# Will this change to a Trainium2 kernel pass its check?

The kernel runs 3 model parts in a row (ditxl, bertb, codegen350) on the 8 cores of one Trainium2 chip. It is written with Tile and Bass and kept as a source tree under src/, which a build step joins into one file. The check builds it, runs it in the instruction-level simulator with the race detector on, and compares the outputs with a reference. The source before the change passes.

## The change

~~~diff
--- a/src/bertb/ff.py
+++ b/src/bertb/ff.py
@@ -51,8 +51,6 @@
         dve.tensor_tensor(t.b_r[:, f, :], out, t.b_x1b[:, f, :], ALU.add).then_inc(s.bd_dve, 1)
 def ln(k):
     t, s = k.t, k.s
-    k.pe.wait_ge(s.ck_act, 6)
-    k.pe.wait_ge(s.ck_dve, 6)
     m = Norm(t.b_r[:], t.b_rb[:], t.b_c[:], t.b_sq[:], t.b_rstd[:], t.b_t[:], t.eps5[:], c.D, STATS, (s.bd_pe, s.bd_dve, s.bd_act), {"pe": 2, "dve": 1, "act": 0})
     norm(k, m, 2, t.b_y[:], t.b_cols[:, c.G_M : c.G_M + 6], t.b_cols[:, c.B_M : c.B_M + 6])
 
--- a/src/bertb/heads.py
+++ b/src/bertb/heads.py
@@ -3,7 +3,7 @@
 from src.bertb import qkv
 from src.ditxl.config import NT as N
 BASE = dict(pe=4 * N + 2, max=2 * N, row=2, exp=2 * N, pv=2, mix=4)
-def run(k):
+def run(k, before, fill):
     t, s, pe = k.t, k.s, k.pe
     a = attn.Heads(c.NT, c.E, c.AUG, c.SCALE, qkv.BANKS, (6, 7), (t.b_qT0, t.b_qT1), (t.b_kT0, t.b_kT1), t.b_vA, t.b_pT, t.b_nmax, t.b_rec, t.b_mix, BASE)
     pe.wait_ge(s.bq_act, 2)
@@ -13,6 +13,7 @@
             qkv.turn_v(k)
             pe.wait_ge(s.bq_act, 4)
         attn.s_tile(k, a, 0, i), attn.maximum(k, a, 0, i)
+    before()
     pe.wait_ge(s.up_act, 10)
-    attn.second_half(k, a)
+    attn.second_half(k, a, fill)
 
--- a/src/bertb/oproj.py
+++ b/src/bertb/oproj.py
@@ -16,7 +16,6 @@
     t, s, pe, dve = k.t, k.s, k.pe, k.dve
     ps = k.bank(TURN, dt=BF)[:, : c.KC * c.L].rearrange("p (f l) -> p f l", l=c.L)
     pe.wait_ge(s.x_bmix, exchange.RECV)
-    pe.wait_ge(s.ro_act, 2)
     for f in range(c.KC):
         last = pe.transpose(ps[:, f, :], t.b_mr[:, f, :], t.ident[: c.L, : c.L])
     last.then_inc(s.bo_pe, 1)
--- a/src/codegen350/keys.py
+++ b/src/codegen350/keys.py
@@ -8,23 +8,28 @@
 def key_t(k, b):
     v, i = tile(k, b)
     return v[:, i, :, :].rearrange("p h e -> p (h e)")
-def turn(k, g, bank):
-    s, pe, engine = k.s, k.pe, (k.act, k.dve)[g % 2]
-    first = c.GROUP * g
+ORDER = (6, 7, 8, 9, 10, 11, 0, 1, 2, 3, 4, 5)
+BANKS = (0, 6, 7)
+def turn(k, r):
+    s, pe, engine = k.s, k.pe, (k.act, k.dve)[r % 2]
+    first = c.GROUP * ORDER[r]
     v, i = tile(k, first)
     if i == 0:
         n = c.KEYS[first // c.PIECE]
         pe.wait_ge(k.ring[n % RING], 16 * (n // RING + 1))
-    if g >= 3:
-        pe.wait_ge((s.ck_act, s.ck_dve)[(g - 3) % 2], (g - 3) // 2 + 1)
-    ps = k.bank(bank, dt=BF)
+    if r >= 3:
+        pe.wait_ge((s.ck_act, s.ck_dve)[(r - 3) % 2], (r - 3) // 2 + 1)
+    ps = k.bank(BANKS[r % 3], dt=BF)
     for b in range(c.GROUP):
         last = pe.transpose(ps[:, 128 * b : 128 * b + 128], v[:, i + b, :, :].rearrange("p h e -> p (h e)"), k.t.ident[:])
     last.then_inc(s.ck_pe, 1)
-    engine.wait_ge(s.ck_pe, g + 1)
+    engine.wait_ge(s.ck_pe, r + 1)
     out, src = v[:, i : i + c.GROUP, :, :].rearrange("p b h e -> p b (h e)"), ps.rearrange("p (b n) -> p b n", n=128)
     if engine is k.act:
         engine.copy(out, src).then_inc(s.ck_act, 1)
     else:
         engine.tensor_copy(out, src).then_inc(s.ck_dve, 1)
+def turned(k, engine, n):
+    engine.wait_ge(k.s.ck_act, n // 2)
+    engine.wait_ge(k.s.ck_dve, n // 2)
 
--- a/src/codegen350/qkv.py
+++ b/src/codegen350/qkv.py
@@ -3,7 +3,6 @@
 from src.common.norm_t import Norm, affine, center, mean_pe, scaled, variance
 from src.common.stream import RING
 from src.codegen350 import config as c
-from src.codegen350.rot import ROT
 BANKS = {"q": 0, "k": 4, "v": 5, "qr": 1, "kr": 2}
 STATS = (6, 7)
 def hand_over(k):
@@ -39,8 +38,6 @@
         dve.wait_ge(s.cq_pe, i + 1)
         dve.tensor_copy(out[:], k.bank(BANKS[n])[:, : c.B]).then_inc(s.cq_dve, 1)
         pe.wait_ge(s.cq_dve, 2 + i)
-        if i == 0:
-            pe.wait_ge(s.cr_dve, ROT)
         pe.matmul(k.bank(BANKS[n + "r"])[:, : c.B], t.c_rot[:], out[:], start=True, stop=True).then_inc(s.cq_pe, 1)
     act.wait_ge(s.cq_pe, 3)
     act.copy(t.c_v[:], k.bank(BANKS["v"])[:, : c.B]).then_inc(s.cq_act, 1)
--- a/src/common/attn.py
+++ b/src/common/attn.py
@@ -82,15 +82,18 @@
     dve.reciprocal(a.rec[:], o[:, :, a.e : a.e + 1]).then_inc(s.at_mix, 1)
     dve.wait_ge(s.at_mix, a.b["mix"] + 2 * h + 1)
     dve.tensor_mul(a.mix[:, :, a.e * h : a.e * h + a.e], o[:, :, : a.e], a.rec[:].to_broadcast([128, n, a.e])).then_inc(s.at_mix, 1)
-def second_half(k, a):
-    n = a.n
+def second_half(k, a, fill=()):
+    n, fill = a.n, iter(fill)
+    more = lambda: next(fill, lambda: None)()
     row(k, a, 0)
     empty_row(k, a, 0, k.act)
     for i in range(n):
         s_tile(k, a, 1, i)
         maximum(k, a, 1, i)
+        more()
         t_tile(k, a, 0, i)
         exp(k, a, 0, i)
+        more()
         if i:
             pv(k, a, 0, i - 1)
     row(k, a, 1)
@@ -100,6 +103,7 @@
     for i in range(n):
         t_tile(k, a, 1, i)
         exp(k, a, 1, i)
+        more()
         if i:
             pv(k, a, 1, i - 1)
     pv(k, a, 1, n - 1)
--- a/src/common/kernel.py
+++ b/src/common/kernel.py
@@ -5,13 +5,13 @@
 BF, F32 = mybir.dt.bfloat16, mybir.dt.float32
 ALU, ACT, AX = mybir.AluOpType, mybir.ActivationFunctionType, mybir.AxisListType
 class Kernel:
-    def __init__(self, tc, ins, outs, sems, plan, slab, psum):
+    def __init__(self, tc, ins, outs, sems, plan, psum):
         nc = tc.nc
         self.tc, self.nc, self.ins, self.outs = tc, nc, ins, outs
         self.pe, self.act, self.dve, self.pool, self.sp = nc.tensor, nc.scalar, nc.vector, nc.gpsimd, nc.sync
         self.s = SimpleNamespace(**{n: tc.alloc_semaphore(n) for n in sems})
         self.t = place_all(nc, plan)
-        self.slab, self.psum = slab, psum
+        self.psum = psum
         self.ring = [getattr(self.s, n) for n in STREAM]
     def bank(self, b, n=1, dt=F32):
         v = self.psum[:, b * BANK : (b + n) * BANK]
--- a/src/common/sems.py
+++ b/src/common/sems.py
@@ -11,5 +11,5 @@
 CODEGEN350 = (
     "rows_c cr_pe cr_dve ck_pe ck_act ck_dve x_hand_c cl_pe cl_dve cl_act cq_pe cq_dve cq_act cs_pe cs_dve cs_act cf_pe cf_act cf_dve x_part x_out"
 ).split()
-NAMES = ["su_pool", "su_dve", "sent", "sent_ff", "sent0", "own0", "at_pe", "at_max", "at_row", "at_exp", "at_pv", "at_mix", *DITXL, *BERTB, *CODEGEN350, *STREAM]
+NAMES = ["su_pool", "su_dve", "end", "sent", "sent_ff", "sent0", "own0", "at_pe", "at_max", "at_row", "at_exp", "at_pv", "at_mix", *DITXL, *BERTB, *CODEGEN350, *STREAM]
 
--- a/src/ditxl/ln1.py
+++ b/src/ditxl/ln1.py
@@ -13,20 +13,20 @@
 def turn(k, j):
     t, s, pe = k.t, k.s, k.pe
     pe.wait_ge(s.ln_nm, j + 1)
-    if j >= 3:
-        pe.wait_ge(s.ln_ev, j - 2)
-        pe.wait_ge(s.ln_evd, j - 2)
-    slot, xh = k.bank(2 * (j % 3), 2, BF), t.d_xh[:, j % 3, :].rearrange("n (p f) -> n p f", f=c.KC)
+    if j >= 2:
+        pe.wait_ge(s.ln_ev, j - 1)
+        pe.wait_ge(s.ln_evd, j - 1)
+    slot, xh = k.bank(3 * (j % 2), 3), t.d_xh[:, j % 3, :].rearrange("n (p f) -> n p f", f=c.KC)
     for f in range(c.KC):
-        at = 128 * f if f < 5 else 1024 + 128 * (f - 5)
-        last = pe.transpose(slot[:, at : at + 128], xh[:, :, f], t.ident[:])
+        last = pe.matmul(slot[:, 128 * f : 128 * f + 128], xh[:, :, f], t.ident[:], start=True, stop=True)
     last.then_inc(s.ln_tp, 1)
 def empty(k, j):
     t, s, act, dve = k.t, k.s, k.act, k.dve
-    slot = k.bank(2 * (j % 3), 2, BF)
+    slot = k.bank(3 * (j % 2), 3)[:, : 128 * c.KC].rearrange("p (f n) -> p f n", n=128)
     out = t.d_xT[:, :, 128 * j : 128 * j + 128]
     act.wait_ge(s.ln_tp, j + 1)
-    act.copy(out[:, 0:5, :], slot[:, 0:640].rearrange("p (f n) -> p f n", n=128)).then_inc(s.ln_ev, 1)
+    act.copy(out[:, 0:4, :], slot[:, 0:4, :])
+    act.copy(out[:, 8, :], slot[:, 8, :]).then_inc(s.ln_ev, 1)
     dve.wait_ge(s.ln_tp, j + 1)
-    dve.tensor_copy(out[:, 5:9, :], slot[:, 1024:1536].rearrange("p (f n) -> p f n", n=128)).then_inc(s.ln_evd, 1)
+    dve.tensor_copy(out[:, 4:8, :], slot[:, 4:8, :]).then_inc(s.ln_evd, 1)
 
--- a/src/main.py
+++ b/src/main.py
@@ -1,7 +1,7 @@
 from concourse import mybir
 from src.common.kernel import Kernel
 from src.common.sems import NAMES
-from src.plan import PLAN, SLAB
+from src.plan import PLAN
 from src.schedule import program
 ALL = ("core_a", "core_b", "hbm")
 def input_shard_spec():
@@ -22,7 +22,7 @@
     return spec
 def tile_stack_ditxl_bertb_codegen350_kernel(tc, ins, outs):
     nc = tc.nc
-    with nc.sbuf_tensor("slab", [128, SLAB // 2], mybir.dt.bfloat16) as slab, nc.psum_tensor("banks", [128, 4096], mybir.dt.float32) as psum:
-        k = Kernel(tc, ins, outs, NAMES, PLAN, slab, psum)
+    with nc.psum_tensor("banks", [128, 4096], mybir.dt.float32) as psum:
+        k = Kernel(tc, ins, outs, NAMES, PLAN, psum)
         program(k)
 
--- a/src/plan.py
+++ b/src/plan.py
@@ -32,9 +32,10 @@
 K3, end = c.key(k3_at, 3, "oproj")
 PLAN = CONST + D_COLS + B_COLS + C_CONSTS + EARLY + D_FF + B_FF + C_VALUES + C_WEIGHTS + MIDDLE + B_OVER_WO + B_OVER_FF
 PLAN += C_WO + ROWS + B_ACTS + B_FIRST + C_ACTS + K0 + K1 + K2 + K3
-SLAB = END - BASE
-FREE = SLAB - end
+FREE = END - BASE - end
 assert values_end <= b_ff_at and k0_end <= MIDDLE_AT and weights_end <= k0_at and over_wo_end <= ff_at and wo_end <= ROWS_AT
 assert c_acts_end <= k2_at and acts_end <= FIRST_AT, (c_acts_end - k2_at, acts_end - FIRST_AT)
 assert FREE >= 0, FREE
+BEFORE = ("c_row", "c_cs", "c_one", "c_csc", "c_swap")
+LAST = {n for n, *_ in C_CONSTS + C_VALUES + C_WEIGHTS + C_WO + C_ACTS + K0 + K1 + K2 + K3 if n not in BEFORE} | {"ident", "ones", "eps5", "b_cols"}
 
--- a/src/schedule.py
+++ b/src/schedule.py
@@ -8,9 +8,10 @@
 from src.codegen350 import keys, rot, scores
 from src.codegen350 import load as cload
 from src.codegen350 import qkv as cqkv
+from src import stream_order as stream
+from src.plan import LAST
 from src.common import exchange, setup
 from src.ditxl import columns, down, heads, ln1, load, mod, oproj, out, own, qkv, stats, up
-from src.stream_order import stream
 BF = mybir.dt.bfloat16
 def start(k):
     k.act.preload_act_table_set("exp_and_others")
@@ -53,32 +54,41 @@
     down.total(k, 0, 1), bqkv.hand_over(k, 1)
     up.up(k, 1, 0)
     down.total(k, 0, 2)
+    up.up(k, 1, 1)
 def bertb(k):
     bqkv.fixed(k)
     boproj.residual(k)
     bqkv.products(k), bqkv.empty(k)
-    up.up(k, 1, 1), up.up(k, 1, 2)
-    bheads.run(k)
+    bheads.run(k, lambda: up.up(k, 1, 2), [lambda m=m: down.down(k, 1, m, m + 1) for m in range(9)])
     boproj.send_mix(k, 8)
+    k.pe.wait_ge(k.s.at_mix, 8)
+    for r in range(4):
+        keys.turn(k, r)
     rot.ranks(k), rot.masks(k)
-    down.down(k, 1, 0, 9)
-    out.rows(k, 0)
+    keys.turned(k, k.pe, 4)
     boproj.project(k), boproj.ln(k)
     down.residual(k, 1)
     for p in range(3):
         down.total(k, 1, p)
-    out.rows(k, 1)
+    out.rows(k, 0), out.rows(k, 1)
     ff.up(k), ff.residual(k)
-    rot.rotation(k, 0)
-    k.pe.wait_ge(k.s.cr_dve, 22)
-    for g in range(keys.GROUPS):
-        keys.turn(k, g, (0, 6, 7)[g % 3])
-    ff.down(k), ff.ln(k)
+    for r in range(4, 8):
+        keys.turn(k, r)
+    ff.down(k)
+    keys.turned(k, k.pe, 8)
+    ff.ln(k)
     cqkv.hand_over(k)
     bout.rows(k)
+    rot.rotation(k, 1)
+    k.pe.wait_ge(k.s.br_act, 1)
+    k.pe.wait_ge(k.s.bd_act, 5)
+    for r in range(8, 12):
+        keys.turn(k, r)
 def codegen350(k):
     cqkv.zero(k)
+    keys.turned(k, k.pe, 12)
     cqkv.ln(k)
+    k.pe.wait_ge(k.s.cr_dve, rot.ROT)
     cqkv.products(k)
     scores.scores(k), scores.maximum(k)
     cff.up(k)
@@ -87,21 +97,26 @@
     scores.values(k)
     cff.share(k), cff.finish(k)
 def program(k):
-    tc, nc = k.tc, k.nc
+    tc, nc, s, t = k.tc, k.nc, k.s, k.t
     k.y0, k.y1 = nc.dram_tensor("y0_rows", [768, 1152], BF), nc.dram_tensor("y1_rows", [384, 768], BF)
-    with tc.tile_critical(name="layers"):
-        stream(k)
+    def store(*pairs):
+        for arm in tc.SwitchCoreId([mybir.EngineType.SP], n=128):
+            if arm.logical % 8 == 0:
+                for out, src in pairs:
+                    nc.sync.dma_start(out, src)
+    with tc.tile_critical(name="ditxl_bertb"):
+        stream.before_codegen(k)
         start(k)
         ditxl(k)
         bertb(k)
+        exchange.wait_rank0(k, k.sp, [s.x_y0_0, s.x_y0_1], 2)
+    store((k.outs[0][:, :], k.y0[:, :]))
+    with tc.tile_critical(name="codegen350", done={(s.end, 1): [v[:] for n, v in vars(t).items() if n in LAST] + [k.psum[:]]}):
+        stream.in_codegen(k)
         codegen350(k)
-        k.dve.wait_ge(k.s.x_out, exchange.RECV)
-        k.pool.wait_ge(k.s.sent, 17 * exchange.SENT)
-        k.pool.wait_ge(k.s.sent_ff, 6 * exchange.SENT)
-        exchange.wait_rank0(k, k.sp, [k.s.x_y0_0, k.s.x_y0_1, k.s.x_y1_0], 3)
-    for arm in tc.SwitchCoreId([mybir.EngineType.SP], n=128):
-        if arm.logical % 8 == 0:
-            nc.sync.dma_start(k.outs[0][:, :], k.y0[:, :])
-            nc.sync.dma_start(k.outs[1][:, :], k.y1[:, :])
-            nc.sync.dma_start(k.outs[2].rearrange("t (r f) -> t r f", r=8), k.t.c_y[:])
+        exchange.wait_rank0(k, k.sp, [s.x_y1_0], 3)
+        k.pool.wait_ge(s.x_out, exchange.RECV)
+        k.pool.wait_ge(s.sent, 17 * exchange.SENT)
+        k.pool.memset(t.c_nm[:], 0.0).then_inc(s.end, 1)
+    store((k.outs[1][:, :], k.y1[:, :]), (k.outs[2].rearrange("t (r f) -> t r f", r=8), t.c_y[:]))
 
--- a/src/stream_order.py
+++ b/src/stream_order.py
@@ -2,7 +2,7 @@
 from src.codegen350 import load as g
 from src.common.exchange import RECV
 from src.ditxl import load as d
-def stream(k):
+def before_codegen(k):
     s, wait = k.s, k.sp.wait_ge
     d.first(k)
     d.second(k)
@@ -25,6 +25,8 @@
     wait(s.sent_ff, 96)
     g.qkv(k)
     g.values(k, 0), g.values(k, 1)
+def in_codegen(k):
+    s, wait = k.s, k.sp.wait_ge
     wait(s.x_hand_c, RECV)
     g.values(k, 2), g.values(k, 3)
     wait(s.bu_pe, 3)
~~~

## Review

The diff splits one critical section in two and moves key turns, down.down and waits inside src/schedule.py. Which calls stand ahead of and behind the moved ones in the present order?

~~~text
$ cat -n src/schedule.py | sed -n '1,80p'
1	from concourse import mybir
2	from src.bertb import ff, qkv as bqkv
3	from src.bertb import heads as bheads
4	from src.bertb import load as bload
5	from src.bertb import oproj as boproj
6	from src.bertb import out as bout
7	from src.codegen350 import ff as cff
8	from src.codegen350 import keys, rot, scores
9	from src.codegen350 import load as cload
10	from src.codegen350 import qkv as cqkv
11	from src.common import exchange, setup
12	from src.ditxl import columns, down, heads, ln1, load, mod, oproj, out, own, qkv, stats, up
13	from src.stream_order import stream
14	BF = mybir.dt.bfloat16
15	def start(k):
16	    k.act.preload_act_table_set("exp_and_others")
17	    setup.constants(k)
18	    qkv.fixed(k)
19	    load.rows(k)
20	    bload.rows(k)
21	    cload.rows(k)
22	    stats.own(k, 6)
23	    mod.silu(k, 7)
24	    k.act.preload_act_table_set("natural_log_exp_and_others")
25	    mod.first(k, 7)
26	    columns.columns(k, 4)
27	    columns.second_biases(k)
28	    stats.columns(k, 6)
29	    for j in range(7):
30	        if j < 6:
31	            ln1.scale(k, j), ln1.turn(k, j)
32	        if j:
33	            ln1.empty(k, j - 1)
34	        if j == 2:
35	            mod.first_total(k, 7)
36	    mod.apply_first(k)
37	def ditxl(k):
38	    heads.run(k)
39	    mod.second_total(k, 0)
40	    oproj.send_mix(k)
41	    own.own_rows(k, 2)
42	    bqkv.columns(k, 6)
43	    for u in range(2):
44	        oproj.project(k, u)
45	        oproj.ln2(k, u)
46	        oproj.send_h2(k, u)
47	    for p in range(3):
48	        up.up(k, 0, p)
49	    down.residual(k, 0)
50	    down.down(k, 0, 0, 7)
51	    down.total(k, 0, 0), bqkv.hand_over(k, 0)
52	    down.down(k, 0, 7, 9)
53	    down.total(k, 0, 1), bqkv.hand_over(k, 1)
54	    up.up(k, 1, 0)
55	    down.total(k, 0, 2)
56	def bertb(k):
57	    bqkv.fixed(k)
58	    boproj.residual(k)
59	    bqkv.products(k), bqkv.empty(k)
60	    up.up(k, 1, 1), up.up(k, 1, 2)
61	    bheads.run(k)
62	    boproj.send_mix(k, 8)
63	    rot.ranks(k), rot.masks(k)
64	    down.down(k, 1, 0, 9)
65	    out.rows(k, 0)
66	    boproj.project(k), boproj.ln(k)
67	    down.residual(k, 1)
68	    for p in range(3):
69	        down.total(k, 1, p)
70	    out.rows(k, 1)
71	    ff.up(k), ff.residual(k)
72	    rot.rotation(k, 0)
73	    k.pe.wait_ge(k.s.cr_dve, 22)
74	    for g in range(keys.GROUPS):
75	        keys.turn(k, g, (0, 6, 7)[g % 3])
76	    ff.down(k), ff.ln(k)
77	    cqkv.hand_over(k)
78	    bout.rows(k)
79	def codegen350(k):
80	    cqkv.zero(k)
~~~

Lines 43-78 show the old order: down.down ran whole at line 64, and the key turns followed rot.rotation(k, 0) and a wait for cr_dve 22. The read stopped at line 80, but the diff prints the old closing waits. The diff now calls exchange.wait_rank0 twice and drops the sent_ff wait. How do src/common/exchange.py's counts and wait_rank0 work?

~~~text
$ cat -n src/common/exchange.py | sed -n '1,70p'
1	from concourse.replica_groups import CoreAddress, get_dma_mask_from_physical, logical_to_physical_core_id
2	RECV = 16
3	SENT = 16
4	TO0 = 4
5	def gather(k, every, mine, sem, pattern):
6	    k.pool.remote_dma_broadcast_einops(every, mine, sem, k.s.sent, repeat=pattern)
7	def scatter(k, every, mine, sem, pattern, sent=None):
8	    k.pool.remote_dma_broadcast_einops(every, mine, sem, sent or k.s.sent, rearrange=pattern)
9	def to_rank0(k, dst_of, src, sem):
10	    for arm in k.pool.switch_core_id(n=128):
11	        rank = arm.logical % 8
12	        if rank == 0:
13	            k.pool.dma_start(dst_of(0), src).then_inc(k.s.own0, 16)
14	            continue
15	        here = logical_to_physical_core_id(arm.logical)
16	        there = logical_to_physical_core_id(arm.logical - rank)
17	        mask, engines = get_dma_mask_from_physical(here, there), 0
18	        for bit in range(16):
19	            if mask >> bit & 1 and bin(engines).count("1") < TO0:
20	                engines |= 1 << bit
21	        peer = CoreAddress.from_physical(there)
22	        k.pool.remote_dma(dst_of(rank), src, sem, k.s.sent0, peer.pnc, peer.rid, engines)
23	def wait_rank0(k, engine, sems, sends):
24	    for arm in engine.switch_core_id(n=128):
25	        if arm.logical % 8:
26	            engine.wait_ge(k.s.sent0, sends * TO0)
27	            continue
28	        engine.wait_ge(k.s.own0, 16 * sends)
29	        for sem in sems:
30	            engine.wait_ge(sem, 7 * TO0)
~~~

Lines 9-30 show wait_rank0 waits own0 for 16 times sends on rank 0 and sent0 for 4 times sends elsewhere, then each arrival semaphore on rank 0. The diff splits it into sends 2 and 3. A first hazard is that a third send could meet the count for two. What does src/bertb/out.py, which schedule.py line 78 calls, send, and after which wait?

~~~text
$ cat -n src/bertb/out.py | sed -n '1,40p'
1	from src.common import exchange
2	from src.common.kernel import BF
3	from src.bertb import config as c
4	BANK = 0
5	def rows(k):
6	    t, s, pe, act = k.t, k.s, k.pe, k.act
7	    pe.wait_ge(s.bd_dve, 11)
8	    ps = k.bank(BANK, dt=BF)[: c.L, : c.D]
9	    for f in range(c.KC):
10	        last = pe.transpose(ps[:, 128 * f : 128 * f + 128], t.b_y[:, f, :], t.ident[:])
11	    last.then_inc(s.br_pe, 1)
12	    act.wait_ge(s.br_pe, 1)
13	    act.copy(t.b_out[:], ps).then_inc(s.br_act, 1)
14	    k.pool.wait_ge(s.br_act, 1)
15	    exchange.to_rank0(k, lambda r: k.y1[c.L * r : c.L * (r + 1), :], t.b_out[:], s.x_y1_0)
~~~

For the other two sends, schedule.py calls out.rows from src/ditxl. Does src/ditxl/out.py order its sends by any wait on own0 or sent0, so that a third send follows the completion of the first two?

~~~text
$ cat -n src/ditxl/out.py | sed -n '1,40p'
1	from src.common import exchange
2	from src.common.kernel import BF
3	from src.ditxl import config as c
4	BANKS = ((0, 4), (1, 2))
5	def rows(k, u):
6	    t, s, pe, act = k.t, k.s, k.pe, k.act
7	    pe.wait_ge(s.rd_dve, 10 * u + 10)
8	    for i, (b, f0, n) in enumerate(((BANKS[u][0], 0, 5), (BANKS[u][1], 5, 4))):
9	        ps = k.bank(b, dt=BF)[: c.L, :]
10	        for f in range(n):
11	            last = pe.transpose(ps[:, 128 * f : 128 * f + 128], t.d_y[:, u, f0 + f, :], t.ident[:])
12	        last.then_inc(s.ro_pe, 1)
13	        act.wait_ge(s.ro_pe, 2 * u + i + 1)
14	        act.copy(t.d_out[:, u, 128 * f0 : 128 * (f0 + n)], ps[:, : 128 * n]).then_inc(s.ro_act, 1)
15	    h = c.HALVES[u]
16	    k.pool.wait_ge(s.ro_act, 2 * u + 2)
17	    exchange.to_rank0(k, lambda r: k.y0[384 * h + c.L * r : 384 * h + c.L * (r + 1), :], t.d_out[:, u, :], (s.x_y0_0, s.x_y0_1)[u])
~~~

Both files send from k.pool with no own0 or sent0 wait among their lines: bertb/out.py line 14 waits br_act, ditxl/out.py line 16 waits ro_act. The first hazard is thus open on own0 and sent0. Do other lines of src/ touch own0, sent0 or sent_ff and would they order the third send?

~~~text
$ grep -rnE 'own0|sent0|sent_ff|wait_rank0|to_rank0|\bsent\b|pool\.wait_ge' src
src/ditxl/down.py:16:            dve.wait_ge(s.sent_ff, 3 * exchange.SENT)
src/ditxl/down.py:30:            k.pool.wait_ge(s.dn_dve, 9 * u + m + 1)
src/ditxl/down.py:32:            exchange.scatter(k, t.d_pr[:, u, :, f, :], t.d_part[:, :, f, :], getattr(s, f"x_ff_{u}{p}"), "R p S m l -> S p R m l", s.sent_ff)
src/ditxl/stats.py:21:    k.pool.wait_ge(s.sd_dve, 3)
src/ditxl/mod.py:38:    k.pool.wait_ge(s.md_dve, dve_at + 2)
src/ditxl/out.py:16:    k.pool.wait_ge(s.ro_act, 2 * u + 2)
src/ditxl/out.py:17:    exchange.to_rank0(k, lambda r: k.y0[384 * h + c.L * r : 384 * h + c.L * (r + 1), :], t.d_out[:, u, :], (s.x_y0_0, s.x_y0_1)[u])
src/ditxl/oproj.py:12:    k.pool.wait_ge(s.at_mix, 4)
src/ditxl/oproj.py:51:        k.pool.wait_ge(s.op_dve, DVE * u + 6 + 3 * p + 3)
src/schedule.py:99:        k.pool.wait_ge(k.s.sent, 17 * exchange.SENT)
src/schedule.py:100:        k.pool.wait_ge(k.s.sent_ff, 6 * exchange.SENT)
src/schedule.py:101:        exchange.wait_rank0(k, k.sp, [k.s.x_y0_0, k.s.x_y0_1, k.s.x_y1_0], 3)
src/common/setup.py:7:    pool.wait_ge(s.su_pool, 3)
src/common/setup.py:9:    pool.wait_ge(s.su_pool, 4)
src/common/exchange.py:6:    k.pool.remote_dma_broadcast_einops(every, mine, sem, k.s.sent, repeat=pattern)
src/common/exchange.py:7:def scatter(k, every, mine, sem, pattern, sent=None):
src/common/exchange.py:8:    k.pool.remote_dma_broadcast_einops(every, mine, sem, sent or k.s.sent, rearrange=pattern)
src/common/exchange.py:9:def to_rank0(k, dst_of, src, sem):
src/common/exchange.py:13:            k.pool.dma_start(dst_of(0), src).then_inc(k.s.own0, 16)
src/common/exchange.py:22:        k.pool.remote_dma(dst_of(rank), src, sem, k.s.sent0, peer.pnc, peer.rid, engines)
src/common/exchange.py:23:def wait_rank0(k, engine, sems, sends):
src/common/exchange.py:26:            engine.wait_ge(k.s.sent0, sends * TO0)
src/common/exchange.py:28:        engine.wait_ge(k.s.own0, 16 * sends)
src/common/sems.py:14:NAMES = ["su_pool", "su_dve", "sent", "sent_ff", "sent0", "own0", "at_pe", "at_max", "at_row", "at_exp", "at_pv", "at_mix", *DITXL, *BERTB, *CODEGEN350, *STREAM]
src/stream_order.py:25:    wait(s.sent_ff, 96)
src/bertb/qkv.py:28:    k.pool.wait_ge(s.rd_dve, 1 + 3 * p + 3)
src/bertb/out.py:14:    k.pool.wait_ge(s.br_act, 1)
src/bertb/out.py:15:    exchange.to_rank0(k, lambda r: k.y1[c.L * r : c.L * (r + 1), :], t.b_out[:], s.x_y1_0)
src/bertb/oproj.py:13:    k.pool.wait_ge(k.s.at_mix, at_mix)
src/codegen350/ff.py:47:    pool.wait_ge(s.cf_act, 5)
src/codegen350/ff.py:48:    pool.wait_ge(s.cf_dve, 1)
src/codegen350/ff.py:57:    pool.wait_ge(s.cf_dve, 2)
src/codegen350/qkv.py:10:    k.pool.wait_ge(k.s.bd_dve, 11)
~~~

The rule of the race detector decides whether a wait that a later, unordered increment could meet is reported. Which pages state how increments and waits on one semaphore must be ordered?

~~~text
$ grep -rnE '[Ss]emaphore.{0,40}[Rr]ac|[Rr]ace.{0,60}[Ss]emaphore|SemaphoreRace|semaphore_race' docs
(library or docs, not printed)
~~~

The complete list in src/ shows own0 and sent0 are raised in exchange.py lines 13 and 22 and waited for in lines 26 and 28; no pool wait on either exists. Stream_order.py line 25 waits for sent_ff 96. The docs grep gave no rule for ordered increments. Where in lib/concourse is the race detector's rule on semaphores stated?

~~~text
$ grep -rnE '[Ss]emaphore.{0,60}[Rr]ac(e|y)|[Rr]ac(e|y).{0,60}[Ss]em|detect_race|race_detect' lib/concourse
(library or docs, not printed)
~~~

The grep pointed to lib/concourse/race_detector.pyi line 42, where the SemaphoreRace class is declared. Does the text of that file say when a wait on a count races with an increment?

~~~text
$ cat -n lib/concourse/race_detector.pyi | sed -n '1,80p'
(library or docs, not printed)
~~~

The other open side is how far SP is ordered ahead of the pool queue: src/stream_order.py line 25 waits sent_ff 96 before its last loads. What does SP wait for before wait_rank0, and could anything there or on its semaphores hold back the third send?

~~~text
$ cat -n src/stream_order.py | sed -n '1,50p'
1	from src.bertb import load as b
2	from src.codegen350 import load as g
3	from src.common.exchange import RECV
4	from src.ditxl import load as d
5	def stream(k):
6	    s, wait = k.s, k.sp.wait_ge
7	    d.first(k)
8	    d.second(k)
9	    b.first(k)
10	    b.up(k, 0)
11	    wait(s.x_mix0, RECV)
12	    wait(s.at_pv, 2)
13	    b.up(k, 1), b.up(k, 2)
14	    wait(s.x_h2_02, RECV)
15	    b.up(k, 3), b.down(k, 0)
16	    wait(s.x_hand1, RECV)
17	    wait(s.op_pe, 10)
18	    b.down(k, 1), b.down(k, 2), g.keys(k, 2), g.keys(k, 3), g.keys(k, 0)
19	    wait(s.x_bmix, RECV)
20	    wait(s.up_pe, 10)
21	    wait(s.dn_pe, 18)
22	    b.down(k, 3)
23	    g.keys(k, 1), g.out(k)
24	    wait(s.rd_pe, 6)
25	    wait(s.sent_ff, 96)
26	    g.qkv(k)
27	    g.values(k, 0), g.values(k, 1)
28	    wait(s.x_hand_c, RECV)
29	    g.values(k, 2), g.values(k, 3)
30	    wait(s.bu_pe, 3)
31	    g.ff(k)
~~~

Race_detector.pyi line 42 only declares the class; it states no rule. Stream_order.py lines 6-27 are waits and loads on SP; the diff puts wait_rank0 after line 27, and they raise none of the semaphores that pool waits for in the listed out.py lines. Does docs/trainium-docs/programming-models state when an increment beside a threshold wait is a race?

~~~text
$ grep -rnE '(increment|`then_inc`|inc).{0,120}(race|unordered|not ordered|other increment|another|any order|partial|out of order).{0,80}|wait_ge.{0,100}(race|ordered|exact|sum|mix)' docs/trainium-docs/programming-models
(library or docs, not printed)
~~~

A second hazard comes from the diff: down.down of half 1 now runs in nine pieces inside second_half, while attention holds banks 6 and 7 for its output. Which banks does src/ditxl/down.py use, and which waits guard them and the sends that down.down makes?

~~~text
$ cat -n src/ditxl/down.py | sed -n '1,60p'
1	from src.common import exchange
2	from src.common.kernel import ALU
3	from src.common.stream import RING
4	from src.ditxl import config as c
5	BANKS = ((0, 4, 5), (1, 2, 3))
6	SUM_BANKS = ((0, 4, 5), (1, 2, 3))
7	def down(k, u, first, last_chunk):
8	    t, s, pe, dve = k.t, k.s, k.pe, k.dve
9	    if first == 0:
10	        if u == 0:
11	            for i in (c.WDN, c.WDN + 1):
12	                pe.wait_ge(k.ring[i % RING], 16 * (i // RING + 1))
13	            pe.wait_ge(s.op_act, 12)
14	        else:
15	            pe.wait_ge(s.up_act, 10)
16	            dve.wait_ge(s.sent_ff, 3 * exchange.SENT)
17	    for m in range(first, last_chunk):
18	        if m >= 3:
19	            pe.wait_ge(s.dn_dve, 9 * u + m - 2)
20	        ps = k.bank(BANKS[u][m % 3])[:, :384]
21	        for j, n in enumerate(c.CHUNKS):
22	            if m == 0:
23	                pe.wait_ge(s.up_act, 5 * u + j + 1)
24	            mm = pe.matmul(ps, t.d_wdn[:n, j, 128 * m : 128 * m + 128], t.d_hid[:n, j, :], start=j == 0, stop=j == 4)
25	        mm.then_inc(s.dn_pe, 1)
26	        dve.wait_ge(s.dn_pe, 9 * u + m + 1)
27	        dve.tensor_copy(t.d_part[:, :, m, :], ps.rearrange("p (s l) -> p s l", s=8)).then_inc(s.dn_dve, 1)
28	        if m % 3 == 2:
29	            p = m // 3
30	            k.pool.wait_ge(s.dn_dve, 9 * u + m + 1)
31	            f = slice(m - 2, m + 1)
32	            exchange.scatter(k, t.d_pr[:, u, :, f, :], t.d_part[:, :, f, :], getattr(s, f"x_ff_{u}{p}"), "R p S m l -> S p R m l", s.sent_ff)
33	def residual(k, u):
34	    t, dve = k.t, k.dve
35	    dve.tensor_tensor(t.d_r[:, u], t.d_r[:, u], t.d_mbd[:].unsqueeze(2).to_broadcast([128, c.KC, c.L]), ALU.add).then_inc(k.s.rd_dve, 1)
36	def total(k, u, p):
37	    t, s, pe, dve = k.t, k.s, k.pe, k.dve
38	    ps = k.bank(SUM_BANKS[u][p])[:, : 3 * c.L]
39	    f = slice(3 * p, 3 * p + 3)
40	    pe.wait_ge(getattr(s, f"x_ff_{u}{p}"), exchange.RECV)
41	    pe.wait_ge(s.dn_dve, 9 * u + 7 + p)
42	    for r in range(8):
43	        mm = pe.matmul(ps, t.ident[:], t.d_pr[:, u, r, f, :], start=r == 0, stop=r == 7)
44	    mm.then_inc(s.rd_pe, 1)
45	    dve.wait_ge(s.rd_pe, 3 * u + p + 1)
46	    if p == 0:
47	        dve.wait_ge(s.rd_dve, 10 * u + 1)
48	    for m in range(3):
49	        j = 3 * p + m
50	        dve.scalar_tensor_tensor(t.d_y[:, u, j, :], ps[:, c.L * m : c.L * m + c.L], t.d_mod[:, 3, j : j + 1], t.d_r[:, u, j, :], ALU.mult, ALU.add).then_inc(s.rd_dve, 1)
~~~

Down.py lines 5 and 20 put half 1 in banks 1, 2, 3; line 19 guards reuse by dn_dve, and line 32 raises sent_ff, neither own0 nor sent0. The docs grep printed no rule on unordered increments. Which banks does the code under src/bertb name beside banks 1 to 3?

~~~text
$ grep -rnE 'BANKS? =|BANKS\b.*=|TURN =|STATS =|k\.bank\(' src/bertb
src/bertb/ff.py:5:UP, DOWN, STATS = (1, 2, 3), (4, 5), (6, 7)
src/bertb/ff.py:12:        out = k.bank(UP[q])[:, : PER * c.L]
src/bertb/ff.py:40:            out = k.bank(DOWN[f // 3])[:, c.L * (f % 3) : c.L * (f % 3) + c.L]
src/bertb/ff.py:50:        out = k.bank(DOWN[g])[:, : 3 * c.L].rearrange("p (f l) -> p f l", l=c.L)
src/bertb/qkv.py:6:BANKS = (0, 4, 5)
src/bertb/qkv.py:12:    ps = k.bank(bank, dt=BF)[:, : c.ROWS]
src/bertb/qkv.py:39:            ps = k.bank(BANKS[i])[:, : c.T]
src/bertb/qkv.py:48:    ps = [k.bank(b)[:, : c.T] for b in BANKS]
src/bertb/qkv.py:64:    ps = k.bank(BANKS[2], dt=BF)[:, : c.T]
src/bertb/out.py:4:BANK = 0
src/bertb/out.py:8:    ps = k.bank(BANK, dt=BF)[: c.L, : c.D]
src/bertb/oproj.py:6:TURN, GROUP, STATS = 0, (4, 5), (6, 7)
src/bertb/oproj.py:17:    ps = k.bank(TURN, dt=BF)[:, : c.KC * c.L].rearrange("p (f l) -> p f l", l=c.L)
src/bertb/oproj.py:28:        out = k.bank(GROUP[g])[:, : 3 * c.L]
~~~

The result shows BERT q, k, v and attention naming banks 0, 4, 5 (qkv.py line 6) with 6, 7 from the diff's heads.py, so the down pieces in banks 1 to 3 share none of these. Bank users of the key turns were not all read. Does the check report the split wait on own0 and sent0?

## Verdict

1. The change closes block ditxl_bertb with wait_rank0 for 2 sends; before, the one such wait came last, for all 3.
2. to_rank0 (exchange.py 13, 22) raises own0 by 16 on rank 0 and sent0 on the other ranks; wait_rank0 (26, 28) waits 4 * sends and 16 * sends. The grep over src/ shows no other user of either.
3. The three sends are ditxl/out.py 17, for u 0 and 1, and bertb/out.py 15. All stand in the first block. Just ahead of them Pool waits for ro_act 2 and 4, then br_act 1; the grep shows no Pool wait on own0 or sent0, and nothing read makes the third send follow the SP wait.
4. Hence own0 >= 32, or sent0 >= 8, can be met with increments of the third send while an earlier one is unfinished. The old total, 48 or 12, could be met in one way. On rank 0 x_y0_0 and x_y0_1 cover only the peers' rows, not its own. This weighs most: likely a semaphore race.
5. Down pieces in attention: banks 1, 2, 3 (down.py 5) against 0, 4, 5 (bertb/qkv.py 6) and 6, 7 (heads.py in the diff); no bank is shared.
6. An SP wait for sent_ff 96 remains at stream_order.py 25.
7. Still open, weighed lower: key turns in banks 0, 6, 7 around oproj, norm and out; the wide ln1 slots; the placement of tiles without the slab; the LAST list; the dropped ro_act wait; rot.rotation(k, 1) and ROT.

Forecast: semaphore race.

## The check

~~~text
tile_stack_ditxl_bertb_codegen350.py: 42 modules, 1659 lines
E   concourse.bass_interp.WorkerRaceCondition: Worker process crashed during simulation: 2 (exit code 1), 3 (exit code 1), 4 (exit code 1), 5 (exit code 1), 6 (exit code 1), 7 (exit code 1), 8 (exit code 1)
E   Worker 2 raised bass_rust.SemaphoreRace: Pool (I-4677) increments semaphore 106 from 8 to 12 and is not ordered after SP (I-5006)'s wait for it >= 8, which can be met by Pool (I-3706) (incremented it to 4), Pool (I-3979) (incremented it to 8) and also by Pool (I-3979) (incremented it to 8) and this update: on hardware the wait may pass after either.
E   (The other workers' errors are in this exception's `raised`, and on stderr.)
1 failed
~~~

## Finding the cause

The output answers the question: worker 2 names Pool raising semaphore 106 from 8 to 12 against the SP wait for 8, the split sent0 wait. Do the other workers' messages in check.log name the same pair, or another hazard besides?

~~~text
$ grep -rnE 'raised|SemaphoreRace|RaceCondition|is not ordered' check.log
29:bass_rust.SemaphoreRace: Pool (I-4679) increments semaphore 106 from 8 to 12 and is not ordered after SP (I-5008)'s wait for it >= 8, which can be met by Pool (I-3708) (incremented it to 4), Pool (I-3981) (incremented it to 8) and also by Pool (I-3981) (incremented it to 8) and this update: on hardware the wait may 
43:bass_rust.SemaphoreRace: Pool (I-4681) increments semaphore 106 from 8 to 12 and is not ordered after SP (I-5010)'s wait for it >= 8, which can be met by Pool (I-3710) (incremented it to 4), Pool (I-3983) (incremented it to 8) and also by Pool (I-3983) (incremented it to 8) and this update: on hardware the wait may 
57:bass_rust.SemaphoreRace: Pool (I-4669) increments semaphore 106 from 8 to 12 and is not ordered after SP (I-4996)'s wait for it >= 8, which can be met by Pool (I-3698) (incremented it to 4), Pool (I-3971) (incremented it to 8) and also by Pool (I-3971) (incremented it to 8) and this update: on hardware the wait may 
71:bass_rust.SemaphoreRace: Pool (I-4677) increments semaphore 106 from 8 to 12 and is not ordered after SP (I-5006)'s wait for it >= 8, which can be met by Pool (I-3706) (incremented it to 4), Pool (I-3979) (incremented it to 8) and also by Pool (I-3979) (incremented it to 8) and this update: on hardware the wait may 
85:bass_rust.SemaphoreRace: Pool (I-4667) increments semaphore 106 from 8 to 12 and is not ordered after SP (I-4994)'s wait for it >= 8, which can be met by Pool (I-3696) (incremented it to 4), Pool (I-3969) (incremented it to 8) and also by Pool (I-3969) (incremented it to 8) and this update: on hardware the wait may 
99:bass_rust.SemaphoreRace: Pool (I-4673) increments semaphore 106 from 8 to 12 and is not ordered after SP (I-5000)'s wait for it >= 8, which can be met by Pool (I-3702) (incremented it to 4), Pool (I-3975) (incremented it to 8) and also by Pool (I-3975) (incremented it to 8) and this update: on hardware the wait may 
113:bass_rust.SemaphoreRace: Pool (I-4671) increments semaphore 106 from 8 to 12 and is not ordered after SP (I-4998)'s wait for it >= 8, which can be met by Pool (I-3700) (incremented it to 4), Pool (I-3973) (incremented it to 8) and also by Pool (I-3973) (incremented it to 8) and this update: on hardware the wait may
127:E   concourse.bass_interp.WorkerRaceCondition: Worker process crashed during simulation: 2 (exit code 1), 3 (exit code 1), 4 (exit code 1), 5 (exit code 1), 6 (exit code 1), 7 (exit code 1), 8 (exit code 1)
128:E   Worker 2 raised bass_rust.SemaphoreRace: Pool (I-4677) increments semaphore 106 from 8 to 12 and is not ordered after SP (I-5006)'s wait for it >= 8, which can be met by Pool (I-3706) (incremented it to 4), Pool (I-3979) (incremented it to 8) and also by Pool (I-3979) (incremented it to 8) and this update: on h
129:E   (The other workers' errors are in this exception's `raised`, and on stderr.)
~~~

Where does the changed source now name wait_rank0, to_rank0, own0 and sent0, so that an edit covers each line?

~~~text
$ grep -rnE 'wait_rank0|to_rank0|own0|sent0' src
src/ditxl/out.py:17:    exchange.to_rank0(k, lambda r: k.y0[384 * h + c.L * r : 384 * h + c.L * (r + 1), :], t.d_out[:, u, :], (s.x_y0_0, s.x_y0_1)[u])
src/schedule.py:112:        exchange.wait_rank0(k, k.sp, [s.x_y0_0, s.x_y0_1], 2)
src/schedule.py:117:        exchange.wait_rank0(k, k.sp, [s.x_y1_0], 3)
src/common/exchange.py:9:def to_rank0(k, dst_of, src, sem):
src/common/exchange.py:13:            k.pool.dma_start(dst_of(0), src).then_inc(k.s.own0, 16)
src/common/exchange.py:22:        k.pool.remote_dma(dst_of(rank), src, sem, k.s.sent0, peer.pnc, peer.rid, engines)
src/common/exchange.py:23:def wait_rank0(k, engine, sems, sends):
src/common/exchange.py:26:            engine.wait_ge(k.s.sent0, sends * TO0)
src/common/exchange.py:28:        engine.wait_ge(k.s.own0, 16 * sends)
src/common/sems.py:14:NAMES = ["su_pool", "su_dve", "end", "sent", "sent_ff", "sent0", "own0", "at_pe", "at_max", "at_row", "at_exp", "at_pv", "at_mix", *DITXL, *BERTB, *CODEGEN350, *STREAM]
src/bertb/out.py:15:    exchange.to_rank0(k, lambda r: k.y1[c.L * r : c.L * (r + 1), :], t.b_out[:], s.x_y1_0)
~~~

The seven messages printed, workers 2 to 8 being the crashed ones, name one pair: Pool raising semaphore 106 from 8 to 12 beside the SP wait for 8. The grep gives the lines to edit: exchange.py 9, 13, 22, 23, 26, 28, sems.py 14, schedule.py 112, 117, ditxl/out.py 17 and bertb/out.py 15. Does a second pair of semaphores for the y1 send cure it?

The message names semaphore 106: Pool raises it from 8 to 12, not ordered after the SP wait for 8. By the counts it is sent0, raised by 4 per send at exchange.py line 22. The wait is schedule.py line 112 of the changed source, wait_rank0 with sends 2, which waits 2 * 4 = 8 at exchange.py line 26. The sends are ditxl/out.py line 17 for u 0 and 1, then bertb/out.py line 15 in the same block. Pool waits br_act before the third, which says nothing of SP. The third send's increment by 4 can replace that of the first, so y0 may be taken for sent too early. The change set it off by splitting the wait for all 3. Rank 0 has the same pattern on own0, 32 against 48.

~~~diff
--- a/src/bertb/out.py
+++ b/src/bertb/out.py
@@ -12,5 +12,5 @@
     act.wait_ge(s.br_pe, 1)
     act.copy(t.b_out[:], ps).then_inc(s.br_act, 1)
     k.pool.wait_ge(s.br_act, 1)
-    exchange.to_rank0(k, lambda r: k.y1[c.L * r : c.L * (r + 1), :], t.b_out[:], s.x_y1_0)
+    exchange.to_rank0(k, lambda r: k.y1[c.L * r : c.L * (r + 1), :], t.b_out[:], s.x_y1_0, s.own1, s.sent1)
 
--- a/src/common/exchange.py
+++ b/src/common/exchange.py
@@ -6,11 +6,11 @@
     k.pool.remote_dma_broadcast_einops(every, mine, sem, k.s.sent, repeat=pattern)
 def scatter(k, every, mine, sem, pattern, sent=None):
     k.pool.remote_dma_broadcast_einops(every, mine, sem, sent or k.s.sent, rearrange=pattern)
-def to_rank0(k, dst_of, src, sem):
+def to_rank0(k, dst_of, src, sem, own, sent):
     for arm in k.pool.switch_core_id(n=128):
         rank = arm.logical % 8
         if rank == 0:
-            k.pool.dma_start(dst_of(0), src).then_inc(k.s.own0, 16)
+            k.pool.dma_start(dst_of(0), src).then_inc(own, 16)
             continue
         here = logical_to_physical_core_id(arm.logical)
         there = logical_to_physical_core_id(arm.logical - rank)
@@ -19,13 +19,13 @@
             if mask >> bit & 1 and bin(engines).count("1") < TO0:
                 engines |= 1 << bit
         peer = CoreAddress.from_physical(there)
-        k.pool.remote_dma(dst_of(rank), src, sem, k.s.sent0, peer.pnc, peer.rid, engines)
-def wait_rank0(k, engine, sems, sends):
+        k.pool.remote_dma(dst_of(rank), src, sem, sent, peer.pnc, peer.rid, engines)
+def wait_rank0(k, engine, sems, sends, own, sent):
     for arm in engine.switch_core_id(n=128):
         if arm.logical % 8:
-            engine.wait_ge(k.s.sent0, sends * TO0)
+            engine.wait_ge(sent, sends * TO0)
             continue
-        engine.wait_ge(k.s.own0, 16 * sends)
+        engine.wait_ge(own, 16 * sends)
         for sem in sems:
             engine.wait_ge(sem, 7 * TO0)
 
--- a/src/common/sems.py
+++ b/src/common/sems.py
@@ -11,5 +11,5 @@
 CODEGEN350 = (
     "rows_c cr_pe cr_dve ck_pe ck_act ck_dve x_hand_c cl_pe cl_dve cl_act cq_pe cq_dve cq_act cs_pe cs_dve cs_act cf_pe cf_act cf_dve x_part x_out"
 ).split()
-NAMES = ["su_pool", "su_dve", "end", "sent", "sent_ff", "sent0", "own0", "at_pe", "at_max", "at_row", "at_exp", "at_pv", "at_mix", *DITXL, *BERTB, *CODEGEN350, *STREAM]
+NAMES = ["su_pool", "su_dve", "end", "sent", "sent_ff", "sent0", "own0", "sent1", "own1", "at_pe", "at_max", "at_row", "at_exp", "at_pv", "at_mix", *DITXL, *BERTB, *CODEGEN350, *STREAM]
 
--- a/src/ditxl/out.py
+++ b/src/ditxl/out.py
@@ -14,5 +14,5 @@
         act.copy(t.d_out[:, u, 128 * f0 : 128 * (f0 + n)], ps[:, : 128 * n]).then_inc(s.ro_act, 1)
     h = c.HALVES[u]
     k.pool.wait_ge(s.ro_act, 2 * u + 2)
-    exchange.to_rank0(k, lambda r: k.y0[384 * h + c.L * r : 384 * h + c.L * (r + 1), :], t.d_out[:, u, :], (s.x_y0_0, s.x_y0_1)[u])
+    exchange.to_rank0(k, lambda r: k.y0[384 * h + c.L * r : 384 * h + c.L * (r + 1), :], t.d_out[:, u, :], (s.x_y0_0, s.x_y0_1)[u], s.own0, s.sent0)
 
--- a/src/schedule.py
+++ b/src/schedule.py
@@ -109,12 +109,12 @@
         start(k)
         ditxl(k)
         bertb(k)
-        exchange.wait_rank0(k, k.sp, [s.x_y0_0, s.x_y0_1], 2)
+        exchange.wait_rank0(k, k.sp, [s.x_y0_0, s.x_y0_1], 2, s.own0, s.sent0)
     store((k.outs[0][:, :], k.y0[:, :]))
     with tc.tile_critical(name="codegen350", done={(s.end, 1): [v[:] for n, v in vars(t).items() if n in LAST] + [k.psum[:]]}):
         stream.in_codegen(k)
         codegen350(k)
-        exchange.wait_rank0(k, k.sp, [s.x_y1_0], 3)
+        exchange.wait_rank0(k, k.sp, [s.x_y1_0], 1, s.own1, s.sent1)
         k.pool.wait_ge(s.x_out, exchange.RECV)
         k.pool.wait_ge(s.sent, 17 * exchange.SENT)
         k.pool.memset(t.c_nm[:], 0.0).then_inc(s.end, 1)
~~~

The check likely passes. own0 and sent0 are then raised by two sends and waited for at 32 and 8; own1 and sent1 by one send and waited for at 16 and 4, so each wait has one way to be met. The early y0 store stays. The hazards left open, such as the key turns' banks, could still show.

~~~text
tile_stack_ditxl_bertb_codegen350.py: 42 modules, 1659 lines
Relative error of output 0 in the simulator: 2.426e-03
Relative error of output 1 in the simulator: 5.659e-03
Relative error of output 2 in the simulator: 7.353e-03
1 passed
~~~

## Why

The change splits one wait_rank0 with sends 3 into one with sends 2 and, in the next block, one with sends 3. The sends of ditxl/out.py line 17, for u 0 and 1, and of bertb/out.py line 15 raised one shared sent0 by 4 each. The printed SemaphoreRace says that Pool raises semaphore 106 from 8 to 12, not ordered after SP's wait for 8; the counts match sent0. With own1 and sent1 for the third send, the check passed. That patch split own0 too, so the runs do not isolate own0's part.

In these runs a wait for two of three sends on a shared count, with the third not ordered after it, failed, while wait_rank0 for all the sends on its count held, in the source before the change and in the version that passed.

Read before the verdict: src/schedule.py:1-80, src/common/exchange.py:1-70, src/bertb/out.py:1-40, src/ditxl/out.py:1-40, lib/concourse/race_detector.pyi:1-80, src/stream_order.py:1-50, src/ditxl/down.py:1-60.
